# Will this change to a Trainium2 kernel pass its check?

The kernel runs 3 model parts in a row (t5enc, olmod, granited) on the 8 cores of one Trainium2 chip. It is written with Tile and Bass and kept as a source tree under src/, which a build step joins into one file. The check builds it, runs it in the instruction-level simulator with the race detector on, and compares the outputs with a reference. The source before the change passes.

## The change

~~~diff
--- a/src/common/handover.py
+++ b/src/common/handover.py
@@ -2,13 +2,10 @@
 from src.common.types import I32, OWN
 def columns_to_rows(exchange, rows, mine):
     exchange.gather(rows[:], mine[: rows.shape[0], :])
-def add_rows(nc, banks, rows, moves, start=False):
-    chunks = banks[0].shape[1]
-    for c in range(chunks):
-        for h, bank in enumerate(banks):
-            half = rows[:, 1024 * h + c : 1024 * (h + 1) : chunks]
-            kw = dict(start=start and c == 0, stop=False, skip_group_check=True)
-            nc.tensor.matmul(bank[64 * h : 64 * (h + 1), c, :], half, moves, **kw)
+def open_columns(nc, banks, columns, ident):
+    for h, bank in enumerate(banks):
+        own = slice(64 * h, 64 * (h + 1))
+        nc.tensor.matmul(bank[own], ident[:, own], columns, start=True, stop=False, skip_group_check=True)
 def add_halves(nc, out, banks, halves, moves):
     n, chunks = moves.shape[1], banks[0].shape[1]
     for a in range(0, chunks, chunks // 2):
--- a/src/granited/stages.py
+++ b/src/granited/stages.py
@@ -19,9 +19,10 @@
     return k.sb("xt_in", [P, KCH, BATCH], BF16), k.mask
 def while_scattered(k):
     k.first_wkv = join_kv(k, k.w["wk", 0], k.w["wv", 0])
+    key_blocks(k, k.w["kc", 0], ALL_BLOCKS[1::2], "first")
     zero_backgrounds(k, ("qx", [BATCH * 32 + 32]), ("ptx", [4, 16 * 32 + 32]))
 def while_gathered(k):
-    key_blocks(k, k.w["kc", 0], ALL_BLOCKS, "first")
+    key_blocks(k, k.w["kc", 0], ALL_BLOCKS[::2], "first")
 def open_layers(k):
     k.landing = {}
     for name, shape in (("mg", [CORES, 2 * BATCH]), ("xm", [KCH, BATCH]), ("hg", [2, KCH * BATCH]), ("xa", [KCH, BATCH])):
--- a/src/olmod/config.py
+++ b/src/olmod/config.py
@@ -20,7 +20,7 @@
 NR = NG // NT
 NEG = -(2.0**100)
 AHEAD = 2
-WARM_B = 12
+WARM_B, WARM_D = 12, 5
 def input_shard_spec():
     cols, own, cache = (None, EVERY), (EVERY,), (None, EVERY, None, None)
     return {
--- a/src/olmod/oproj.py
+++ b/src/olmod/oproj.py
@@ -28,13 +28,13 @@
     k.r_a = k.sb("r_a", [B, 1], F32)
     inverse_rms(k, k.r_a[:], ss[:])
     nc.vector.tensor_copy(k.a_all[:], values(k.b_all))
-    k.diag = k.sb("diag", [B, B], BF16)
-    nc.vector.tensor_scalar(k.diag[:], k.ident_f[:B, :B], k.r_a[:], None, ALU.mult)
+    diag = k.sb("diag", [B, B], BF16)
+    nc.vector.tensor_scalar(diag[:], k.ident_f[:B, :B], k.r_a[:], None, ALU.mult)
     k.x1t = k.sb("x1t", [P, DC, B], BF16)
     for half in range(2):
         part = range(DC // 2 * half, DC // 2 * (half + 1))
         for i, cols in enumerate(columns(rows, DC, part)):
-            accumulate(nc, k.ps_x1[half][:, i, :], [(cols, k.diag[:])], start=False, skip_group_check=True)
+            accumulate(nc, k.ps_x1[half][:, i, :], [(cols, diag[:])], start=False, skip_group_check=True)
         copier(nc, half)[1](k.x1t[:, part.start : part.stop, :], k.ps_x1[half][:])
 def first_residual_rows(k):
     k.nc.gpsimd.memset(k.x1n[32:64], 0.0)
--- a/src/olmod/output.py
+++ b/src/olmod/output.py
@@ -1,11 +1,10 @@
-from src.common.handover import add_halves, add_rows
+from src.common.handover import add_halves, open_columns
 from src.common.types import ALU, BF16, F32, P
 from src.olmod.config import B, DC, NL
 from src.olmod.rows import ROWS2, inverse_rms, sum_squares, values
-def open_columns(k, n):
+def open_residual(k, n):
     k.ps_x2 = [k.ps("x2", [P, DC, n], F32) for _ in range(2)]
-    add_rows(k.nc, k.ps_x2, k.x, k.const["ident"][:B, :n], start=True)
-    add_rows(k.nc, k.ps_x2, k.a_all[:].rearrange("b r n -> b (r n)"), k.diag[:, :n])
+    open_columns(k.nc, [ps[:] for ps in k.ps_x2], k.x1t[:, :, :n], k.const["ident"])
 def second_residual(k, xt, mask):
     nc, n = k.nc, mask.shape[1]
     parts = k.sb("ss_parts", [ROWS2, 1], F32)
--- a/src/olmod/stages.py
+++ b/src/olmod/stages.py
@@ -4,11 +4,11 @@
 from src.olmod.attention import (
     denominators, keys_transpose, mix_to_rows, open_scores, scores, softmax, transpose_weights, weighted_values,
 )
-from src.olmod.config import AHEAD, B, DC, FH, HC, NG, NL, NR, NT, WARM_B
+from src.olmod.config import AHEAD, B, DC, FH, HC, NG, NL, NR, NT, WARM_B, WARM_D
 from src.olmod.consts import build_gains, build_rotation
 from src.olmod.mlp import down, finish_down, gate_up, silu_product, sum_partials, transpose_hidden
 from src.olmod.oproj import first_residual, first_residual_rows, output_projection, residual_on_pe
-from src.olmod.output import open_columns, second_residual
+from src.olmod.output import open_residual, second_residual
 from src.olmod.qkv import project_qk, project_v, rotate_qk, row_scales, transpose_x
 from src.olmod.rows import ROW, ROWS2
 def alloc_x(k):
@@ -95,14 +95,15 @@
     first_residual_rows(k)
     ex.settle(k.ss_mine, k.a_mine, k.b_mine, k.z_mine)
     xt, mask = hand_over()
-    open_columns(k, mask.shape[1])
-    idle("settle", "weights")
+    open_residual(k, mask.shape[1])
+    idle("settle", "first keys")
     k.d_mine = k.sb("d_mine", [B, ROW], F32)
     packed = sum_partials(k)
     place = lambda rank, half: halves(k.d_all, n, 64 * (rank // 4))(half)[:, rank % 4, :]
     ex.gather_pairs(k.d_all, halves(k.d_mine, n), place, rows=n)
     ex.close()
-    idle("keys")
+    idle("more keys")
+    warm_pe(k, WARM_D, k.x1t[:].rearrange("p c b -> p (c b)")[:, :512], ring="tp")
     second_residual(k, xt, mask)
     return xt, packed
 
--- a/src/schedule.py
+++ b/src/schedule.py
@@ -51,8 +51,8 @@
         "constants": lambda: granited.prepare(gran),
         "rotations": lambda: granited_consts.build_rotations(gran),
         "settle": lambda: t5enc_output.settle_outputs(enc),
-        "weights": lambda: granited.while_scattered(gran),
-        "keys": lambda: granited.while_gathered(gran),
+        "first keys": lambda: granited.while_scattered(gran),
+        "more keys": lambda: granited.while_gathered(gran),
     }
 def encoder_parts(enc):
     t5enc_output.alloc_outputs(enc)
~~~

## Review

The change replaces add_rows by an identity matmul over x1t, splits the key_blocks work in two, adds a warm_pe and renames k.diag. Which lines of src/ name open_columns, add_rows, add_halves, k.diag, warm_pe, WARM_B, ps_x2 or x1t?

~~~text
$ grep -rnE 'open_columns|add_rows|add_halves|\.diag\b|warm_pe|WARM_|ps_x2|x1t|ps_x1\b' src
src/olmod/stages.py:2:from src.common.matmul import warm_pe
src/olmod/stages.py:7:from src.olmod.config import AHEAD, B, DC, FH, HC, NG, NL, NR, NT, WARM_B
src/olmod/stages.py:11:from src.olmod.output import open_columns, second_residual
src/olmod/stages.py:74:    warm_pe(k, WARM_B, k.zeros, ring="tp")
src/olmod/stages.py:98:    open_columns(k, mask.shape[1])
src/olmod/config.py:23:WARM_B = 12
src/olmod/output.py:1:from src.common.handover import add_halves, add_rows
src/olmod/output.py:5:def open_columns(k, n):
src/olmod/output.py:6:    k.ps_x2 = [k.ps("x2", [P, DC, n], F32) for _ in range(2)]
src/olmod/output.py:7:    add_rows(k.nc, k.ps_x2, k.x, k.const["ident"][:B, :n], start=True)
src/olmod/output.py:8:    add_rows(k.nc, k.ps_x2, k.a_all[:].rearrange("b r n -> b (r n)"), k.diag[:, :n])
src/olmod/output.py:21:    add_halves(nc, xt, k.ps_x2, rows[:].rearrange("p r n -> p (r n)"), moves)
src/olmod/mlp.py:13:    steps = [[(k.x1t[:, c, :], w[c][:, cols]) for w in (k.wg, k.wu)] for c in chunks]
src/olmod/plan.py:30:    "x1t": place(N.at, 1536),
src/olmod/oproj.py:19:    k.ps_x1 = [k.ps("b", [P, DC // 2, B], F32) for _ in range(2)]
src/olmod/oproj.py:22:        accumulate(k.nc, k.ps_x1[c // 8][:, c % 8, :], part, start=c % 8 == 0, stop=False, skip_group_check=True)
src/olmod/oproj.py:31:    k.diag = k.sb("diag", [B, B], BF16)
src/olmod/oproj.py:32:    nc.vector.tensor_scalar(k.diag[:], k.ident_f[:B, :B], k.r_a[:], None, ALU.mult)
src/olmod/oproj.py:33:    k.x1t = k.sb("x1t", [P, DC, B], BF16)
src/olmod/oproj.py:37:            accumulate(nc, k.ps_x1[half][:, i, :], [(cols, k.diag[:])], start=False, skip_group_check=True)
src/olmod/oproj.py:38:        copier(nc, half)[1](k.x1t[:, part.start : part.stop, :], k.ps_x1[half][:])
src/common/handover.py:5:def add_rows(nc, banks, rows, moves, start=False):
src/common/handover.py:12:def add_halves(nc, out, banks, halves, moves):
src/common/matmul.py:13:def warm_pe(k, n, of, behind=None, ring="warm"):
src/t5enc/stages.py:1:from src.common.matmul import Fillers, warm_pe
src/t5enc/stages.py:18:    warm_pe(k, 8, k.warm)
~~~

The grep showed every user of these names: add_rows occurs in src/olmod/output.py and src/common/handover.py, open_columns in src/olmod/output.py and src/olmod/stages.py, x1t in src/olmod/mlp.py, src/olmod/plan.py line 30 and src/olmod/oproj.py. Where does x1t lie in memory, according to src/olmod/plan.py?

~~~text
$ cat -n src/olmod/plan.py | sed -n '1,80p'
1	from src.common.arena import pack, place, places
2	from src.common.spans import A, B, C, D, E, F, G, H, I, J, K, L, M, N, O, Q, S
3	from src.olmod.config import AHEAD, NG
4	PAGE = 4096
5	def _pages(span):
6	    return [span.at + PAGE * g for g in range(span.size // PAGE)]
7	_KEYS = _pages(L) + _pages(K) + _pages(D)
8	_VALUES = [G.at, M.at + 8192] + _KEYS[:-AHEAD]
9	assert len(_KEYS) == len(_VALUES) == NG
10	PLACES = {
11	    "wqkv": places(8192, I.at, N.at, M.at),
12	    "k": places(PAGE, *_KEYS),
13	    "v": places(PAGE, *_VALUES),
14	    "kt": place(F.at, PAGE, 6),
15	    "wo": place(I.at, 8192),
16	    "z_mine": place(I.at + PAGE, PAGE),
17	    "gate": places(8192, F.at, F.at + 16384, L.at, K.at),
18	    "up": places(8192, F.at + 8192, M.at, L.at + 8192, K.at + 8192),
19	    "down": place(A.at, 8192, 3),
20	    "down_f": place(B.at, PAGE, 2),
21	    "x1n": place(B.at + 2 * PAGE, PAGE),
22	    "res": place(B.at + 3 * PAGE, 2048),
23	    "y_rows": place(B.at + 3 * PAGE + 2048, 2048),
24	    "sg": place(B.at + 4 * PAGE, PAGE),
25	    "xn": place(J.at, PAGE),
26	    "gains": place(S.end - 1024, 1024),
27	    "d_mine": place(E.at + 3072, 544),
28	    "e": place(N.at, 4352),
29	    "et": place(N.at + 4352, 3264),
30	    "x1t": place(N.at, 1536),
31	    "mt_all": place(N.at + 1536, 1536),
32	    "junk": place(N.at + 3072, 256, 2),
33	    "hidt": place(N.at + 3584, 384, 2),
34	}
35	PLACES |= pack(
36	    [C.whole], {"a_all": 4096, "b_all": 4160, "z_all": 4096, "d_all": 2080, "a_mine": 512, "b_mine": 544, "ss_m": 32}
37	)
38	PLACES |= pack(
39	    [(J.at + PAGE, J.end), Q.whole, H.whole],
40	    {
41	        "zeros": 1024, "ident_f": 512, "ones_f": 512, "row_b": 1536, "row_g": 1024, "kt_new": 3072, "v_new": 3072,
42	        "mask_b": 1280, "qm": 768, "rot": 512, "perm": 192, "cols": 32,
43	    },
44	)
45	PLACES |= pack([(E.at + 3072 + 544, E.end)], {"perm_f": 384, "mask_a": 64, "eps": 32})
46	PLACES |= pack(
47	    [(O.at, O.at + 3072), (S.at, S.end - 1024)],
48	    {
49	        "xt": 1536, "sq": 384, "ss_mine": 384, "ss_all": 384, "qkg": 768, "vn": 512, "ss_row": 32, "ss_junk": 384, "scales": 32, "mx": 32, "m": 32,
50	        "nb": 32, "sums": 32, "den": 32, "diag_den": 384, "rden": 384, "mixt": 192, "ss_a": 32, "r_a": 32, "diag": 96, "y_moves": 64,
51	        "ss_parts": 32, "hid": (1024, 2),
52	    },
53	)
54	BANKS = {
55	    "tp": (7, 5, 6),
56	    "b": (0, 1, 2, 3, 4),
57	    "sum": (2, 3),
58	    "x2": (0, 1),
59	}
~~~

Line 30 places x1t at N.at for 1536 bytes; BANKS line 58 gives x2 banks 0 and 1, line 57 sum banks 2 and 3, line 55 tp banks 7, 5, 6. Lines 5-8 of src/olmod/output.py open two x2 banks of shape P by DC by n, and line 21 adds halves with moves; lines 7 and 8 read k.x, k.a_all and k.diag. How does src/common/handover.py index rows into partitions, and which regions of the banks does add_halves touch and read?

~~~text
$ cat -n src/common/handover.py | sed -n '1,40p'
1	import concourse.bass as bass
2	from src.common.types import I32, OWN
3	def columns_to_rows(exchange, rows, mine):
4	    exchange.gather(rows[:], mine[: rows.shape[0], :])
5	def add_rows(nc, banks, rows, moves, start=False):
6	    chunks = banks[0].shape[1]
7	    for c in range(chunks):
8	        for h, bank in enumerate(banks):
9	            half = rows[:, 1024 * h + c : 1024 * (h + 1) : chunks]
10	            kw = dict(start=start and c == 0, stop=False, skip_group_check=True)
11	            nc.tensor.matmul(bank[64 * h : 64 * (h + 1), c, :], half, moves, **kw)
12	def add_halves(nc, out, banks, halves, moves):
13	    n, chunks = moves.shape[1], banks[0].shape[1]
14	    for a in range(0, chunks, chunks // 2):
15	        part = slice(a, a + chunks // 2)
16	        for c in range(part.start, part.stop):
17	            for h, bank in enumerate(banks):
18	                rows = slice(64 * h, 64 * h + n)
19	                kw = dict(start=False, stop=True, skip_group_check=True)
20	                nc.tensor.matmul(bank[64 * h : 64 * (h + 1), c, :], halves[rows, c::chunks], moves[rows, :], **kw)
21	        nc.vector.tensor_copy(out[:64, part, :], banks[0][:64, part, :])
22	        nc.scalar.copy(out[64:, part, :], banks[1][64:, part, :])
23	def own_of_halves(nc, out, halves, pid):
24	    flat, n = halves[:].rearrange("p r n -> p (r n)"), out.shape[0]
25	    nc.gpsimd.tensor_copy(out.bitcast(I32), flat[:n, bass.ds((pid % 4) * OWN, OWN)].bitcast(I32))
26	def select_half(nc, out, ident, pid):
27	    rows, n = out.shape
28	    nc.gpsimd.tensor_copy(out, ident[:rows, bass.ds((pid // 4) * 64, n)])
29	def copy_own(nc, out, every, width, pid):
30	    nc.gpsimd.tensor_copy(out.bitcast(I32), every[:, bass.ds(pid * width, width)].bitcast(I32))
~~~

Which feature order and which scaling does x1t receive in src/olmod/oproj.py, and which lines use a_all and diag?

~~~text
$ cat -n src/olmod/oproj.py | sed -n '1,60p'
1	from src.common.matmul import accumulate, side_by_side
2	from src.common.transpose import columns, copier, transposes
3	from src.common.types import ALU, BF16, D, F32, P
4	from src.olmod.config import B, DC
5	from src.olmod.rows import column_halves, inverse_rms, pack_half, sum_squares, values
6	def output_projection(k):
7	    mt = k.sb("mt_all", [P, DC, B], BF16)
8	    rows = k.a_all[:].rearrange("b r n -> b (r n)")
9	    for half in range(2):
10	        part = range(DC // 2 * half, DC // 2 * (half + 1))
11	        ps = k.ps("tp", [P, DC // 2, B], BF16)
12	        transposes(k.nc, ps, columns(rows, DC, part), k.const["ident"])
13	        copier(k.nc, half)[1](mt[:, part.start : part.stop, :], ps[:])
14	    _, ps = column_halves(k)
15	    side_by_side(k.nc, ps, [[(mt[:, c, :], k.wo[:, c, P * n : P * (n + 1)]) for n in range(2)] for c in range(DC)])
16	    for n in range(2):
17	        pack_half(k, n, ps, k.gains[:, 0, :], k.b_mine)
18	def residual_on_pe(k):
19	    k.ps_x1 = [k.ps("b", [P, DC // 2, B], F32) for _ in range(2)]
20	    for c, cols in enumerate(columns(k.x, DC)):
21	        part = [(cols, k.const["ident"][:B, :B])]
22	        accumulate(k.nc, k.ps_x1[c // 8][:, c % 8, :], part, start=c % 8 == 0, stop=False, skip_group_check=True)
23	def first_residual(k):
24	    nc = k.nc
25	    rows = k.a_all[:].rearrange("b r n -> b (r n)")
26	    ss = k.sb("ss_a", [B, 1], F32)
27	    sum_squares(k, ss[:], k.b_all)
28	    k.r_a = k.sb("r_a", [B, 1], F32)
29	    inverse_rms(k, k.r_a[:], ss[:])
30	    nc.vector.tensor_copy(k.a_all[:], values(k.b_all))
31	    k.diag = k.sb("diag", [B, B], BF16)
32	    nc.vector.tensor_scalar(k.diag[:], k.ident_f[:B, :B], k.r_a[:], None, ALU.mult)
33	    k.x1t = k.sb("x1t", [P, DC, B], BF16)
34	    for half in range(2):
35	        part = range(DC // 2 * half, DC // 2 * (half + 1))
36	        for i, cols in enumerate(columns(rows, DC, part)):
37	            accumulate(nc, k.ps_x1[half][:, i, :], [(cols, k.diag[:])], start=False, skip_group_check=True)
38	        copier(nc, half)[1](k.x1t[:, part.start : part.stop, :], k.ps_x1[half][:])
39	def first_residual_rows(k):
40	    k.nc.gpsimd.memset(k.x1n[32:64], 0.0)
41	    for n in range(2):
42	        x = k.x[:, D // 2 * n : D // 2 * (n + 1)].rearrange("b (r n) -> b r n", r=4)
43	        y = values(k.b_all)[:, 4 * n : 4 * n + 4, :]
44	        k.nc.vector.scalar_tensor_tensor(k.x1n[64 * n : 64 * n + B], y, k.r_a[:], x, ALU.mult, ALU.add)
~~~

The diff passes ALL_BLOCKS halves to key_blocks with the label first. Which lines of src/ define or use key_blocks, ALL_BLOCKS, first_wkv and the label first?

~~~text
$ grep -rnE 'key_blocks|ALL_BLOCKS|first_wkv|"first"|join_kv' src
src/granited/stages.py:6:from src.granited.keys import ALL_BLOCKS, join_kv, key_blocks
src/granited/stages.py:21:    k.first_wkv = join_kv(k, k.w["wk", 0], k.w["wv", 0])
src/granited/stages.py:24:    key_blocks(k, k.w["kc", 0], ALL_BLOCKS, "first")
src/granited/stages.py:37:        wkv = join_kv(k, w["wk", l], w["wv", l]) if l else k.first_wkv
src/granited/stages.py:55:            key_blocks(k, w["kc", l + 1], ALL_BLOCKS[:2])
src/granited/stages.py:61:            key_blocks(k, w["kc", l + 1], ALL_BLOCKS[2:])
src/granited/plan.py:41:    "first": (5, 6),
src/granited/keys.py:5:ALL_BLOCKS = [(t, h) for t in range(2) for h in range(2)]
src/granited/keys.py:6:def key_blocks(k, kc, blocks, ring="kt"):
src/granited/keys.py:11:    with Pipeline(k, "key_blocks") as pipe:
src/granited/keys.py:26:def join_kv(k, wk, wv):
~~~

Lines 9 and 11 of src/common/handover.py map partition 64h+j and chunk c to feature 1024h+16j+c. Does columns in src/common/transpose.py give x1t that same feature order? Open hazards: feature order and rounding; x1t bytes overwritten at N.at; first banks 5 and 6 shared with tp; unordered key_blocks.

~~~text
$ cat -n src/common/transpose.py | sed -n '1,60p'
1	def columns(rows, n, which=None):
2	    return [rows[:, c::n] for c in (range(n) if which is None else which)]
3	def transposes(nc, ps, blocks, ident):
4	    for i, block in enumerate(blocks):
5	        rows = block.shape[0]
6	        last = nc.tensor.transpose(ps[:, i, :], block, ident[:rows, :rows] if rows < ident.shape[0] else ident)
7	    return last
8	def half_transposes(nc, outs, blocks, ident, flipped=False):
9	    for out, block in zip(outs, blocks, strict=True):
10	        for g in range(2):
11	            rows = slice(64 * g, 64 * (g + 1))
12	            cols = slice(64 * (1 - g), 64 * (2 - g)) if flipped else rows
13	            nc.tensor.transpose(out[g], block[rows, :], ident[rows, cols])
14	def copier(nc, turn):
15	    return ((nc.vector, nc.vector.tensor_copy), (nc.scalar, nc.scalar.copy))[turn % 2]
~~~

Columns in src/common/transpose.py line 2 steps features by DC from c, matching the feature order of line 9 in src/common/handover.py. src/granited/stages.py line 24 runs all four key blocks on ring first, which src/granited/plan.py line 41 maps to banks 5 and 6. What do key_blocks and join_kv read, write and allocate in src/granited/keys.py?

~~~text
$ cat -n src/granited/keys.py | sed -n '1,50p'
1	from src.common.pipeline import Pipeline
2	from src.common.transpose import copier, transposes
3	from src.common.types import BF16, P
4	from src.granited.config import E, KCH
5	ALL_BLOCKS = [(t, h) for t in range(2) for h in range(2)]
6	def key_blocks(k, kc, blocks, ring="kt"):
7	    nc, kt = k.nc, k.kt
8	    copied = ["copied_dve", "copied_act"]
9	    banks = [k.ps(ring, [P, 8, P], BF16) for _ in range(min(2, len(blocks)))]
10	    out = []
11	    with Pipeline(k, "key_blocks") as pipe:
12	        pipe.done("turned", kc, k.const["ident"])
13	        for h in range(2):
14	            pipe.done(copied[h], kt, *banks)
15	        for i, (t, h) in enumerate(blocks):
16	            ps = banks[i % 2]
17	            if i >= 2:
18	                pipe.wait(nc.tensor, *out[i - 2])
19	            first = [2 * (8 * t + j) + h for j in range(8)]
20	            turned = transposes(nc, ps, [kc[:, P * s : P * s + P] for s in first], k.const["ident"])
21	            pipe.signal(turned, "turned")
22	            dst = kt[:, :, 64 * h : 64 * h + 64].rearrange("p b (q u) -> p b q u", q=4)[:, :, :, 8 * t : 8 * t + 8]
23	            engine, copy = copier(nc, h)
24	            pipe.wait(engine, "turned")
25	            out.append((copied[h], pipe.signal(copy(dst, ps[:].rearrange("p u (b q) -> p b q u", q=4)), copied[h])))
26	def join_kv(k, wk, wv):
27	    t = k.sb("wkv", [P, KCH, 2 * E], BF16)
28	    k.nc.scalar.copy(t[:, :, 0:E], wk[:])
29	    k.nc.gpsimd.tensor_copy(t[:, :, E:], wv[:])
30	    return t
~~~

Which places do kt, kc, join_kv output, qx, ptx and the landing tiles have in src/granited/plan.py, and do any coincide with N.at, where x1t lies?

~~~text
$ cat -n src/granited/plan.py | sed -n '1,60p'
1	from src.common.arena import pack, place, places
2	from src.common.spans import A, B, C, D, E, F, G, H, I, J, K, L, M, N, O, Q, S
3	from src.granited.config import BATCH, KT_PITCH
4	PLACES = {
5	    "kc": places(8192, D.at, I.at),
6	    "wq": places(8192, K.at + 16384, K.at),
7	    "wo": places(8192, K.at + 8192, B.at + 8192),
8	    "wk": place(G.at, 2048),
9	    "wv": place(G.at + 2048, 2048),
10	    "vc": place(G.at + 4096, 8192),
11	    "wkv": place(M.at + 8192, 4096),
12	    "gains": place(H.end - 192, 192),
13	    "gain_g_a": place(H.end - 1216, 1024),
14	    "own_half": place(H.end - 1280, 64),
15	    "angles_wide": place(H.end - 1792, 512),
16	    "angles": place(H.end - 1920, 128),
17	    "wgu": places(16384, L.at, F.at, A.at, A.at + 16384),
18	    "wd": places(8192, F.at + 16384, M.at, C.at, C.at + 8192),
19	}
20	assert A.end == B.at
21	PLACES |= pack([(N.at, O.end)], {"mg": (1024, 2), "xm": (1024, 2), "hg": (2048, 2), "xa": (1024, 2), "out": 4096})
22	PLACES |= pack(
23	    [Q.whole, (B.at + 16384, B.end)],
24	    {
25	        "kt": 2 * BATCH * KT_PITCH, "rot_q0": 256, "rot_q1": 256, "rot_k": 256, "mask": 64, "ones_d": 256, "eps": 32,
26	        "keep": 256, "swap": 256, "cos_sin": 32, "rot_full": 256, "rep_m": 256, "xt_in": 1024, "x_own": 512,
27	    },
28	)
29	PLACES |= pack(
30	    [J.whole, S.whole, E.whole, (H.at, H.end - 1280)],
31	    {
32	        "ptx": 4352, "gain_g_m": 1024, "xr": (256, 2), "qx": 2112, "xg": 1024, "qkv": 192, "vrep": 256, "p": 512, "vxp": 256,
33	        "mixn": 128, "hz": 512, "th": 512, "zu": 512, "hid": 256, "last": 128, "mix_send": (256, 2), "x_send": (128, 2),
34	        "h_send": (256, 2), "fin": 512, "diag": (128, 2), "dsum": (32, 2), "hi": (64, 2), "lo": (64, 2), "root": (128, 2),
35	        "rstd": (128, 2), "bias": (32, 2), "sums": (32, 2), "pn": (32, 2), "tot": (32, 2), "rinv": (32, 2), "pr": (32, 2), "hr": (32, 2),
36	    },
37	)
38	BANKS = {
39	    "s": (0,),
40	    "kt": (2, 3),
41	    "first": (5, 6),
42	    "mm": (4, 5, 6),
43	    "small": (7,),
44	}
~~~

For each block keys.py signals turned and the copied name of its h, so blocks with one parity leave the other copied name unsignalled. How do done, signal, wait and exit of Pipeline treat a name that no instruction signalled, such as copied_dve when both blocks have h equal to 1?

~~~text
$ cat -n src/common/pipeline.py | sed -n '1,80p'
1	from contextlib import ExitStack
2	class Pipeline:
3	    def __init__(self, k, name):
4	        self.k, self.name = k, name
5	        self.counts, self.tiles, self.table = {}, {}, {}
6	        self.section = None
7	    def __enter__(self):
8	        self.stack = ExitStack()
9	        guard = self.k.tc.tile_critical(name=f"{self.k.name}_{self.name}", done=self.table)
10	        self.section = self.stack.enter_context(guard)
11	        return self
12	    def __exit__(self, kind, value, trace):
13	        if kind is None:
14	            for what, count in self.counts.items():
15	                self.table[(self.k.sem(what), count)] = self.tiles.get(what, [])
16	        return self.stack.__exit__(kind, value, trace)
17	    def signal(self, instruction, what):
18	        instruction.then_inc(self.k.sem(what), 1)
19	        self.counts[what] = self.counts.get(what, 0) + 1
20	        return self.counts[what]
21	    def wait(self, engine, what, count=None):
22	        engine.wait_ge(self.k.sem(what), self.counts[what] if count is None else count)
23	    def done(self, what, *tiles):
24	        self.tiles.setdefault(what, []).extend(tiles)
~~~

Pipeline signals semaphores through k.sem and puts each counted name with its final count in the table of tile_critical. Names without signals stay out of the table. The pages in docs/ may describe done tables whose semaphores are used by a later section. Which lines in docs/ describe the done table?

~~~text
$ grep -rnE 'done=|done table|`done`' docs
(library or docs, not printed)
~~~

The docs grep pointed to docs/trainium-docs/programming-models/02-tile.md lines 118 to 160 for critical sections, where counts are said to start at the section's entry so that a semaphore may be shared. What must a kernel guarantee when the same semaphore is shared by sections, and for tiles released under several keys?

~~~text
$ cat -n docs/trainium-docs/programming-models/02-tile.md | sed -n '116,166p'
(library or docs, not printed)
~~~

For sections with done=, 02-tile.md says that a tile listed under several keys is finished once each of them is reached, and that Tile raises the wait_ge counts of the body on a listed semaphore by what it has counted there at entry. Does src/schedule.py open the granited landing tiles at N.at, where x1t still lies for warm_pe?

~~~text
$ cat -n src/schedule.py | sed -n '81,125p'
81	    olmod.alloc_landing(olmo)
82	    t5enc_output.open_outputs(enc, olmo.landing)
83	    for n in range(TH):
84	        t5enc_output.send_output(enc, n)
85	    olmod.alloc_sends(olmo)
86	def olmo_to_granite(olmo, gran, idle):
87	    xt, packed = olmod.finish(olmo, idle, lambda: granited.input_tile(gran))
88	    gran.nc.scalar.preload_act_table(ACT.Sqrt)
89	    gran.loads.take(GATHERED, behind=packed)
90	    granited.open_layers(gran)
91	    olmod_output.store(olmo, olmo.nc.sync)
92	    return xt
~~~

open_layers runs in lines 86-90 of src/schedule.py, after finish returns, so x1t is last read before mg is placed. Feature order, lifetime of x1t, banks and semaphore counts were followed through printed lines. A remaining hazard is refusal: the printed lines did not show the limits of a three-axis matmul operand; that hazard stays open and is weighed as unlikely.

## Verdict

1. The change opens x2 from x1t with identity matmuls, splits key_blocks by h around sum_partials and adds warm_pe over x1t.
2. Values: handover.py lines 9 and 11 send feature 1024h+16j+c to partition 64h+j, chunk c; transpose.py line 2 gives x1t that order. oproj.py lines 22 and 37 already sum x and the scaled a_all. One BF16 rounding is added, likely within tolerance. The start matmul writes the region that add_halves adds to.
3. x1t at N.at: mg shares the bytes, but open_layers places it after finish (schedule.py lines 87-90), after warm_pe. Tile likely orders the landing barrier after those reads; that ordering was not read.
4. Semaphores: the first section counts turned and copied_act to 2, the second turned and copied_dve to 2. pipeline.py lines 14-15 list counted names; by 02-tile.md lines 147 and 157 the values in done= are relative to the entry, and Tile raises the body's wait_ge on a listed semaphore by its count there. Each section lists kt and both banks under its own copy.
5. Banks: first is 5 and 6, sum 2 and 3, x2 0 and 1. warm_pe takes a new tp tile after both sections.
6. Heaviest risk: a build refusal of the three-axis matmul operand, still open. It is weighed as unlikely, so the kernel passes.

Forecast: passes.

## The check

~~~text
tile_stack_t5enc_olmod_granited.py: 49 modules, 2341 lines
Relative error of output 0 in the simulator: 3.908e-03
Relative error of output 1 in the simulator: 6.238e-03
Relative error of output 2 in the simulator: 7.145e-03
1 passed
~~~

## What the pass rests on

The run passed, so x1t, the two key_blocks sections and the x2 opening came out safe. In the changed kernel open_residual and then warm_pe read x1t inside finish, so x1t at N.at stays in use until warm_pe. What do the Tile pages say about a tile that is used after another tile took its bytes?

~~~text
$ grep -rnE 'releas|waiting for tile slot|same offset|offset=|tile slot' docs/trainium-docs/programming-models/02-tile.md
(library or docs, not printed)
~~~

02-tile.md line 48 says of tiles placed with offset= that the first write of one is held back until the last use of those written before it on the same bytes, and line 246 bases a release on all accessors. The change's warm_pe moves the last use of x1t behind sum_partials. Which engines write d_mine in src/olmod/rows.py, through pack_half, and do they also run key copies?

~~~text
$ cat -n src/olmod/rows.py | sed -n '1,50p'
1	from src.common.norms import rsqrt_ln_exp, square_rows
2	from src.common.types import ALU, AX, BF16, D, F32, P
3	from src.olmod.config import B, NL
4	ROW = NL // 2 + 2
5	ROWS2 = 64 + B
6	def values(rows):
7	    return rows[:].bitcast(BF16)[:, :, :NL]
8	def sum_squares(k, out, rows):
9	    k.nc.vector.tensor_reduce(out, rows[:, :, NL // 2 :], AX.XY, ALU.add)
10	def column_halves(k, ring="b"):
11	    tiles = [k.ps(ring, [P, P], F32) for _ in range(2)]
12	    return tiles, [t[64 * n : 64 * n + B, :] for n, t in enumerate(tiles)]
13	def pack_half(k, n, ps, gains, mine):
14	    packed, cols = mine[:].bitcast(BF16), slice(P * (1 - n), P * (2 - n))
15	    square = square_rows(k.nc, mine[:, NL // 2 + n : NL // 2 + n + 1], ps[n], k.junk[n][:], k.nc.scalar)
16	    return square, k.nc.vector.tensor_tensor(packed[:, cols], ps[1 - n], gains[:, cols], ALU.mult)
17	def inverse_rms(k, out, sums):
18	    rsqrt_ln_exp(k, out, sums, 1.0 / D, k.eps)
~~~

Which lines of src/olmod take tiles from the tp ring?

~~~text
$ grep -rnE '"tp"|^NG|^NT|^NR|def keys_transpose|keys_transpose\(|def transpose_weights|transpose_hidden\(k|^NJ|for .* in range|^[A-Z, ]+ = ' src/olmod
src/olmod/stages.py:30:    k.hid = [k.sb("hid", [B, HC], BF16) for _ in range(2)]
src/olmod/stages.py:31:    k.hidt = [k.sb("hidt", [P, FH, B], BF16) for _ in range(2)]
src/olmod/stages.py:32:    k.junk = [k.sb("junk", [B, P], BF16) for _ in range(2)]
src/olmod/stages.py:40:    kt = {0: keys_transpose(k, 0)}
src/olmod/stages.py:42:    for g in range(NG):
src/olmod/stages.py:44:            kt[g] = keys_transpose(k, g)
src/olmod/stages.py:57:    for g in range(NG):
src/olmod/stages.py:74:    warm_pe(k, WARM_B, k.zeros, ring="tp")
src/olmod/stages.py:82:    transpose_hidden(k, 0)
src/olmod/stages.py:87:    transpose_hidden(k, 1)
src/olmod/stages.py:106:    warm_pe(k, WARM_D, k.x1t[:].rearrange("p c b -> p (c b)")[:, :512], ring="tp")
src/olmod/config.py:2:B = 48
src/olmod/config.py:3:DC = D // P
src/olmod/config.py:4:HL = 2
src/olmod/config.py:5:HD = 128
src/olmod/config.py:6:S = 256
src/olmod/config.py:7:NL = OWN
src/olmod/config.py:8:FL = 1024
src/olmod/config.py:9:FH = FL // P // 2
src/olmod/config.py:10:HC = FL // 2
src/olmod/config.py:11:PAIRS = B * HL
src/olmod/config.py:12:GP = 8
src/olmod/config.py:13:NG = PAIRS // GP
src/olmod/config.py:14:SG = P // GP
src/olmod/config.py:15:NJ = S // SG
src/olmod/config.py:16:NJ1 = NJ + 1
src/olmod/config.py:17:EPS = 1e-06
src/olmod/config.py:18:SCALE = 0.088388348
src/olmod/config.py:19:NT = 4
src/olmod/config.py:20:NR = NG // NT
src/olmod/config.py:21:NEG = -(2.0**100)
src/olmod/config.py:22:AHEAD = 2
src/olmod/output.py:6:    k.ps_x2 = [k.ps("x2", [P, DC, n], F32) for _ in range(2)]
src/olmod/output.py:12:    halves = [parts[64 * h : 64 * h + B] for h in range(2)]
src/olmod/output.py:13:    for h in range(2):
src/olmod/output.py:23:    for n in range(2):
src/olmod/inputs.py:4:PIECE = 8 * KIB
src/olmod/inputs.py:7:    k.wd, k.wd_tiles = [[None] * 4 for _ in range(2)], [[], []]
src/olmod/inputs.py:10:    keys, values = ([(which, lambda which=which, g=g: _cache(k, which, g)) for g in range(NG)] for which in "kv")
src/olmod/inputs.py:11:    mlp = [("mlp", lambda n=n: _mlp(k, n)) for n in range(4)]
(93 lines in all)
~~~

pack_half writes d_mine on the vector engine at line 16 of src/olmod/rows.py, and key copies for h equal to 0 are also on the vector engine. The list of 93 lines, being cut off, showed of the tp takers only the two warm_pe calls in src/olmod/stages.py. Which lines of src take a tile from the tp ring, to count the bank of warm_pe?

~~~text
$ grep -rnE '"tp"' src
src/olmod/stages.py:74:    warm_pe(k, WARM_B, k.zeros, ring="tp")
src/olmod/stages.py:106:    warm_pe(k, WARM_D, k.x1t[:].rearrange("p c b -> p (c b)")[:, :512], ring="tp")
src/olmod/mlp.py:19:    tp = k.ps("tp", [P, FH, B], BF16)
src/olmod/plan.py:55:    "tp": (7, 5, 6),
src/olmod/attention.py:11:        ps = k.ps("tp", [P, n, P], BF16)
src/olmod/attention.py:49:        ps = k.ps("tp", [P, j1 - j0, PAIRS], BF16)
src/olmod/attention.py:74:    ps = k.ps("tp", [B, HL, HD], BF16)
src/olmod/qkv.py:9:    ps = k.ps("tp", [P, DC, B], BF16)
src/olmod/qkv.py:41:    ps_v = k.ps("tp", [B, NL], F32)
src/olmod/qkv.py:50:    ps_t = k.ps("tp", [P, 2, B], F32)
src/olmod/oproj.py:11:        ps = k.ps("tp", [P, DC // 2, B], BF16)
~~~

In src/olmod/qkv.py, how often are tp tiles taken?

~~~text
$ cat -n src/olmod/qkv.py | sed -n '1,62p'
1	from src.common.matmul import accumulate
2	from src.common.norms import sum_partitions
3	from src.common.transpose import columns, transposes
4	from src.common.types import ACT, ALU, BF16, CORES, F32, P
5	from src.olmod.config import B, DC, GP, HD, HL, NG, NL, NR, NT, SCALE, SG
6	from src.olmod.rows import inverse_rms
7	def transpose_x(k):
8	    k.xt = k.sb("xt", [P, DC, B], BF16)
9	    ps = k.ps("tp", [P, DC, B], BF16)
10	    transposes(k.nc, ps, columns(k.x, DC), k.const["ident"])
11	    k.nc.vector.tensor_copy(k.xt[:], ps[:])
12	def project_qk(k):
13	    nc = k.nc
14	    wq, wk = k.wqkv[:2]
15	    k.ps_qk = k.ps("b", [P, 2 * HL, B], F32)
16	    for t, w in enumerate((wq, wk)):
17	        for h in range(HL):
18	            accumulate(nc, k.ps_qk[:, HL * t + h, :], [(w[:, c, h * HD : (h + 1) * HD], k.xt[:, c, :]) for c in range(DC)])
19	    sq = k.sb("sq", [P, 2 * HL, B], BF16)
20	    nc.scalar.activation(sq[:], k.ps_qk[:], ACT.Square)
21	    ps_ss = k.ps("b", [1, 2, B], F32)
22	    sum_partitions(nc, ps_ss[:], [sq[:, h::HL, :] for h in range(HL)], k.const["ones"][:, 0:1])
23	    k.ss_mine = k.sb("ss_mine", [1, 2 * B], F32)
24	    nc.vector.tensor_copy(k.ss_mine[:], ps_ss[:].rearrange("o t b -> o (t b)"))
25	def rotate_qk(k):
26	    nc = k.nc
27	    qkg = k.sb("qkg", [P, 2 * HL, B], F32)
28	    nc.vector.tensor_tensor(qkg[:], k.ps_qk[:], k.gqk.unsqueeze(2).to_broadcast([P, 2 * HL, B]), ALU.mult)
29	    ps = k.ps("b", [P, 2 * HL, B], F32)
30	    accumulate(nc, ps[:], [(k.rot[:], qkg[:])])
31	    heads = lambda h: ps[:, h : h + HL, :].rearrange("p h b -> p b h")
32	    n = B // NR
33	    for s in range(NR):
34	        q = heads(0)[:, n * s : n * (s + 1), :].rearrange("p (t l) h -> p t l h", t=NT)
35	        nc.vector.tensor_copy(k.qm[:, s, :, GP * s : GP * (s + 1)].rearrange("p t (l h) -> p t l h", h=HL), q)
36	    new = k.kt_new[:].rearrange("p g i s -> p (g i) s")[:, :, 0].rearrange("p (b h) -> p b h", h=HL)
37	    nc.vector.tensor_copy(new, heads(HL))
38	def project_v(k):
39	    nc = k.nc
40	    wv = k.wqkv[2]
41	    ps_v = k.ps("tp", [B, NL], F32)
42	    accumulate(nc, ps_v[:], [(k.xt[:, c, :], wv[:, c, :]) for c in range(DC)])
43	    vn = k.sb("vn", [B, NL], BF16)
44	    nc.scalar.copy(vn[:], ps_v[:])
45	    nc.gpsimd.dma_start(out=k.v_dram[:, :], in_=vn[:])
46	    src = k.v_dram.rearrange("b n -> (b n)").rearrange("(g i e) -> i g e", g=NG, i=GP)
47	    nc.gpsimd.dma_start(out=k.v_new[0:P:SG, :, :], in_=src)
48	def row_scales(k):
49	    nc = k.nc
50	    ps_t = k.ps("tp", [P, 2, B], F32)
51	    sum_partitions(nc, ps_t[:].rearrange("p t b -> p (t b)"), [k.ss_all[:]], k.ones_f[:CORES, :])
52	    ss, junk = k.sb("ss_row", [P, 2], F32), k.sb("ss_junk", [P, B, HL], F32)
53	    rows = k.perm_f[:].rearrange("p s t i -> p (s t i)").rearrange("p (b h) -> p b h", h=HL)
54	    for i in range(2):
55	        spread = ps_t[:, i, :].unsqueeze(2).to_broadcast([P, B, HL])
56	        kw = dict(scale=1.0, scalar=0.0, op0=ALU.mult, op1=ALU.add, accum_out=ss[:, i : i + 1])
57	        nc.vector.tensor_tensor_reduce(out=junk[:], in0=spread, in1=rows, **kw)
58	    inverse_rms(k, ss[:], ss[:])
59	    k.r_new, k.scales = ss[:, 1:2], k.sb("scales", [P, 2], F32)
60	    nc.vector.tensor_scalar(k.scales[:, 0:1], ss[:, 0:1], SCALE, None, ALU.mult)
61	    nc.vector.tensor_tensor(k.scales[:, 1:2], k.scales[:, 0:1], k.r_new, ALU.mult)
~~~

The tp takers were listed, but not the turns of their loops, so the bank of the new warm_pe was not settled by those lines. Both key sections run between open_residual and add_halves, while the x2 banks 0 and 1 hold the residual. Does the kernel still build when the first ring takes those two banks in place of 5 and 6?

Line 41 of src/granited/plan.py keeps the transposes of both key sections in banks 5 and 6, away from x2 in banks 0 and 1. open_residual writes the residual there before the first keys, and add_halves accumulates onto it after the more keys. On banks 0 and 1 the first transposes would have to wait for the last use of x2, while add_halves, the later user, stands behind them in the tensor engine's order. Tile should find that cycle of tile waits at the build and stop with a deadlock.

~~~diff
--- a/src/granited/plan.py
+++ b/src/granited/plan.py
@@ -38,7 +38,7 @@
 BANKS = {
     "s": (0,),
     "kt": (2, 3),
-    "first": (5, 6),
+    "first": (0, 1),
     "mm": (4, 5, 6),
     "small": (7,),
 }
~~~

A deadlock at the build is likely: Tile's scheduler should report that a tile of the first ring waits for a slot on whose bytes olmod_ps_x2 is still live. No core should run.

~~~text
tile_stack_t5enc_olmod_granited.py: 49 modules, 2341 lines
E   concourse.bass_interp.DeadlockException: Deadlock detected!
E   Tile granited_ps_first_570_5085 (needed by I-8949, InstRemoteWaitInc from src/common/pipeline.py:10) is waiting for a slot of tag 'granited_ps_first_570' (without tag= or offset=, a tile's tag is its name) of pool 'banks' (bufs=1); live tiles on the bytes of that tag's free slots: olmod_ps_x2_567_4949.
E   If tiles on the same bytes must be live at the same time, give one of them other bytes, for example with offset= or a larger ring window.
Core 0 deadlocked waiting for tile slot granited_ps_first_570_5085 (space=PSUM, bytes=262144, tag=Some("granited_ps_first_570_banks_98")) in I-8949
(cores stuck: [0]; every core's waits and its program are in check.log)
1 failed
~~~

## Why

In the changed kernel, open_residual in src/olmod/output.py fills x2 on banks 0 and 1, and add_halves adds to it after both key sections. Line 41 of src/granited/plan.py, which the change leaves alone, puts the first ring on banks 5 and 6, away from x2. With that line set to (0, 1), the build stopped in a deadlock: a granited first tile waited for a slot on whose bytes olmod_ps_x2 was still live. The message names these tiles, not add_halves. The runs isolate this bank choice alone, not the feature order of x1t, its lifetime through warm_pe or the copied counts. In these runs, key blocks placed between the opening of x2 and add_halves passed on banks 5 and 6, and deadlocked at the build on the banks of x2.

Read before the verdict: src/olmod/plan.py:1-80, src/common/handover.py:1-40, src/olmod/oproj.py:1-60, src/common/transpose.py:1-60, src/granited/keys.py:1-50, src/granited/plan.py:1-60, src/common/pipeline.py:1-80, docs/trainium-docs/programming-models/02-tile.md:116-166, src/schedule.py:81-125.
